# Will this change to a Trainium2 kernel pass its check?

The kernel runs 3 model parts in a row (gemma1b, dsv2, olmo1) on the 8 cores of one Trainium2 chip. It is written with Tile and Bass and kept as a source tree under src/, which a build step joins into one file. The check builds it, runs it in the instruction-level simulator with the race detector on, and compares the outputs with a reference. The source before the change passes.

## The change

~~~diff
--- a/src/dsv2/mlp.py
+++ b/src/dsv2/mlp.py
@@ -13,22 +13,27 @@
         for rows in (slice(32, 64), slice(64, 128)):
             k.pool.wait(k.pool.last)
             k.m["d_zeros"] = k.pool.done(k.nc.gpsimd.memset(k.sb[f"d_hid{g}"][rows, 5, :], 0.0))
+def _a(k, g):
+    c0 = half(g)[1]
+    return k.sb["d_a"][:, :, c0 : c0 + GROUPS[g][1]]
 def up_tile(k, g, j, banks):
     sb, (c0, n), size = k.sb, GROUPS[g], HIDDEN[j][1]
-    for w, bank, out in (("d_gate", banks[0], sb["d_a"]), ("d_up", banks[1], sb[f"d_hid{g}"])):
+    for w, bank, out in (("d_gate", banks[0], _a(k, g)), ("d_up", banks[1], sb[f"d_hid{g}"])):
         t = _product(k, g, j, w, bank)
-        k.dve.wait(t, k.m["r2", half(g)[0]], k.m.get("d_a free") if j == 0 else None, k.m["d_zeros"])
+        k.dve.wait(t, k.m["r2", half(g)[0]], k.m["d_hid", 1] if g == 2 else None, k.m["d_zeros"])
         k.m["d_ab", g] = k.banks.free[bank] = tt(k.dve, out[0:size, j, 0:n], k.banks.acc(bank, size, n), sb["r2"][0:size, c0 : c0 + n], ALU.mult)
-def act(k, g, j0=0, j1=6):
-    sb, n, size = k.sb, GROUPS[g][1], HIDDEN[-1][1]
-    parts = [(slice(0, 128), slice(j0, min(j1, 5)))] * (j0 < 5) + [(slice(0, size), slice(5, 6))] * (j1 == 6)
+def _parts(j0, j1):
+    return [(slice(0, 128), slice(j0, min(j1, 5)))] * (j0 < 5) + [(slice(0, HIDDEN[-1][1]), slice(5, 6))] * (j1 == 6)
+def silu(k, g, j0=0, j1=6):
     k.act.wait(k.m["d_ab", g])
-    for rows, tiles in parts:
-        s = activate(k, sb["d_a"][rows, tiles, 0:n], sb["d_a"][rows, tiles, 0:n], ACT.Silu)
-    k.dve.wait(s)
-    for rows, tiles in parts:
-        hid = sb[f"d_hid{g}"][rows, tiles, :]
-        k.m["d_hid", g] = k.m["d_a free"] = tt(k.dve, hid, sb["d_a"][rows, tiles, 0:n], hid, ALU.mult)
+    for rows, tiles in _parts(j0, j1):
+        a = _a(k, g)[rows, tiles, :]
+        k.m["d_silu", g] = activate(k, a, a, ACT.Silu)
+def product(k, g, j0=0, j1=6):
+    k.dve.wait(k.m["d_silu", g])
+    for rows, tiles in _parts(j0, j1):
+        hid = k.sb[f"d_hid{g}"][rows, tiles, :]
+        k.m["d_hid", g] = tt(k.dve, hid, _a(k, g)[rows, tiles, :], hid, ALU.mult)
 def down(k, g, i, quad, bank, on_act):
     sb, n, src = k.sb, GROUPS[g][1], k.sb[f"d_y_src{g}"]
     y = k.banks.acc(bank, 128, 4 * n).rearrange("p (s t) -> p s t", s=4)
--- a/src/phases/last.py
+++ b/src/phases/last.py
@@ -22,8 +22,9 @@
     out.end_scales(k, 0, 5)
     for j in range(6):
         up(0, j)
-    mlp.act(k, 0)
+    mlp.silu(k, 0)
     up(1, 0)
+    mlp.product(k, 0)
     down(0, 0, 1, 2, 3, banks=(4, 5, 6, 7))
     turn_keys(k, (4, 5), 6, 7)
     inputs.load_values(k, 3, k.m["keys read", 3])
@@ -42,10 +43,11 @@
     up(1, 4)
     up(1, 5)
     out.end_scales(k, 1, 4)
-    mlp.act(k, 1)
+    mlp.silu(k, 1)
+    mlp.product(k, 1)
     act_tables.use(k, "exp")
+    up(2, 0), up(2, 1)
     project.center(k, 4)
-    up(2, 0)
     down(1, 0, 1)
     for i in range(3):
         project.project(k, i, 5)
@@ -54,7 +56,7 @@
     inputs.load_values(k, 4, k.m["rows", "y0_2"].read)
     inputs.load_values(k, 5, k.m["d_y", 1].read)
     project.rotate(k, 4, 5)
-    up(2, 1), up(2, 2)
+    up(2, 2)
     attend.scores(k, 0, 96, 4)
     up(2, 3)
     attend.turn_scores(k, 4, 5, 6)
@@ -68,9 +70,11 @@
     attend.mix(k, 0, 96, 4)
     k.finished.output(k.pool, "y1_0")
     act_tables.use(k, "silu")
-    mlp.act(k, 2, 0, 5)
+    mlp.silu(k, 2, 0, 5)
     up(2, 5)
-    mlp.act(k, 2, 5, 6)
+    mlp.product(k, 2, 0, 5)
+    mlp.silu(k, 2, 5, 6)
+    mlp.product(k, 2, 5, 6)
     down(2, 0, 1)
     o_out.w_o(k, 4)
     down(2, 2)
~~~

## Review

The diff moves the gate products of each group into a column slice of the tile d_a, chosen by half(g)[1], and replaces the wait "d_a free" by one on d_hid of group 1. This look asks where d_a, GROUPS, half, d_hid, d_zeros and the table HIDDEN are defined and used in src/.

~~~text
$ grep -rnE 'd_a\b|GROUPS|\bhalf\(|def half|d_hid|d_zeros|HIDDEN|d_silu|d_ab' src
src/gemma1b/config.py:7:HIDDEN = [(128 * j, min(128, FF - 128 * j)) for j in range(7)]
src/gemma1b/config.py:9:GROUPS, EACH = 3, 16
src/gemma1b/inputs.py:5:from src.gemma1b.config import FF, GROUPS, HIDDEN, KT, PAD, WINDOW
src/gemma1b/inputs.py:21:    k.m["x48"] = [k.stream.load(x48[16 * g : 16 * g + 16, :], x[bass.ds(k.sp_pid * 16 + 128 * g, 16), :]) for g in range(GROUPS)]
src/gemma1b/inputs.py:27:    down, n, full = k.ins["gemma1b_w_down"], HIDDEN[-1][1], min(k1, 6)
src/gemma1b/mlp.py:3:from src.gemma1b.config import EACH, FF, HIDDEN, KT
src/gemma1b/mlp.py:5:    sb, pe, (h0, size), slot = k.sb, k.pe, HIDDEN[j], j % 2
src/gemma1b/mlp.py:18:    sb, (h0, size) = k.sb, HIDDEN[j]
src/gemma1b/mlp.py:28:    sb, size = k.sb, HIDDEN[-1][1]
src/gemma1b/mlp.py:37:    for j in range(len(HIDDEN)):
src/gemma1b/mlp.py:44:        for j, (_, size) in enumerate(HIDDEN):
src/gemma1b/plan.py:2:from src.gemma1b.config import EACH, FF, GROUPS, KT, OWN, PAD
src/gemma1b/plan.py:20:    for g in range(GROUPS):
src/gemma1b/plan.py:24:    for g in range(GROUPS):
src/gemma1b/plan.py:28:    row("D", BLOCK * GROUPS, ("act1", [128, 2, 128], BF))
src/common/consts.py:7:GAINS = [("g_a2", "gemma1b_g_a2", 9), ("g_m", "gemma1b_g_m", 9), ("g_m2", "gemma1b_g_m2", 9), ("d_a", "dsv2_g_a", 16), ("d_c", "dsv2_g_c", 4), ("d_m", "dsv2_g_m", 2), ("o_a", "olmo1_g_a", 16)]
src/common/consts.py:8:def half_swap(width):
src/dsv2/config.py:5:HIDDEN = [(128 * j, min(128, FF - 128 * j)) for j in range(6)]
src/dsv2/config.py:7:GROUPS = ((0, 48), (48, 80), (128, 128))
src/dsv2/config.py:8:def half(g):
src/dsv2/config.py:9:    return divmod(GROUPS[g][0], 128)
src/dsv2/inputs.py:5:from src.dsv2.config import FF, HIDDEN, PAD
src/dsv2/inputs.py:32:        rows = 128 if j < 5 else HIDDEN[5][1]
src/dsv2/mlp.py:3:from src.dsv2.config import FF, GROUPS, HIDDEN, half
src/dsv2/mlp.py:5:    (_, n), (h, c0), h0 = GROUPS[g], half(g), HIDDEN[j][0]
src/dsv2/mlp.py:15:            k.m["d_zeros"] = k.pool.done(k.nc.gpsimd.memset(k.sb[f"d_hid{g}"][rows, 5, :], 0.0))
src/dsv2/mlp.py:17:    sb, (c0, n), size = k.sb, GROUPS[g], HIDDEN[j][1]
src/dsv2/mlp.py:18:    for w, bank, out in (("d_gate", banks[0], sb["d_a"]), ("d_up", banks[1], sb[f"d_hid{g}"])):
src/dsv2/mlp.py:20:        k.dve.wait(t, k.m["r2", half(g)[0]], k.m.get("d_a free") if j == 0 else None, k.m["d_zeros"])
src/dsv2/mlp.py:21:        k.m["d_ab", g] = k.banks.free[bank] = tt(k.dve, out[0:size, j, 0:n], k.banks.acc(bank, size, n), sb["r2"][0:size, c0 : c0 + n], ALU.mult)
src/dsv2/mlp.py:23:    sb, n, size = k.sb, GROUPS[g][1], HIDDEN[-1][1]
src/dsv2/mlp.py:25:    k.act.wait(k.m["d_ab", g])
src/dsv2/mlp.py:27:        s = activate(k, sb["d_a"][rows, tiles, 0:n], sb["d_a"][rows, tiles, 0:n], ACT.Silu)
src/dsv2/mlp.py:30:        hid = sb[f"d_hid{g}"][rows, tiles, :]
src/dsv2/mlp.py:31:        k.m["d_hid", g] = k.m["d_a free"] = tt(k.dve, hid, sb["d_a"][rows, tiles, 0:n], hid, ALU.mult)
src/dsv2/mlp.py:33:    sb, n, src = k.sb, GROUPS[g][1], k.sb[f"d_y_src{g}"]
src/dsv2/mlp.py:35:    k.pe.wait(k.m["d_down"], k.m["d_hid", g], k.banks.free[bank])
src/dsv2/mlp.py:39:            t = mm(k, y[:, s, :], sb["d_down"][:, j, 128 * m : 128 * m + 128], sb[f"d_hid{g}"][:, j, :], j == 0, j == 5, mark=j == 5)
src/dsv2/mlp.py:49:    sb, (c0, n) = k.sb, GROUPS[g]
src/dsv2/plan.py:2:from src.dsv2.config import FF, GROUPS, PAD
(45 lines in all)
~~~

GROUPS in src/dsv2/config.py line 7 with half at lines 8-9 gives slices 0:48, 48:128 and 0:128, so group 2 covers both earlier slices; the d_a definition did not show. This look follows the hunk of src/dsv2/mlp.py: what do the readers and writers of d_a and d_hid wait on?

~~~text
$ cat -n src/dsv2/mlp.py | sed -n '1,65p'
1	from src.common.kit import ACT, ALU
2	from src.common.ops import act_copy, activate, copy, mm, tt
3	from src.dsv2.config import FF, GROUPS, HIDDEN, half
4	def _product(k, g, j, w, bank):
5	    (_, n), (h, c0), h0 = GROUPS[g], half(g), HIDDEN[j][0]
6	    k.pe.wait(k.m["d_pad"], k.m[w], k.m["xg", h], k.banks.free[bank])
7	    for kt in range(16):
8	        t = mm(k, k.banks.acc(bank, 128, n), k.sb[w][:, FF * kt + h0 : FF * kt + h0 + 128], k.sb[f"xg{h}"][:, kt // 2, 128 * (kt % 2) + c0 : 128 * (kt % 2) + c0 + n],
9	               kt == 0, kt == 15, mark=kt == 15)
10	    return t
11	def zero_rows(k):
12	    for g in range(3):
13	        for rows in (slice(32, 64), slice(64, 128)):
14	            k.pool.wait(k.pool.last)
15	            k.m["d_zeros"] = k.pool.done(k.nc.gpsimd.memset(k.sb[f"d_hid{g}"][rows, 5, :], 0.0))
16	def up_tile(k, g, j, banks):
17	    sb, (c0, n), size = k.sb, GROUPS[g], HIDDEN[j][1]
18	    for w, bank, out in (("d_gate", banks[0], sb["d_a"]), ("d_up", banks[1], sb[f"d_hid{g}"])):
19	        t = _product(k, g, j, w, bank)
20	        k.dve.wait(t, k.m["r2", half(g)[0]], k.m.get("d_a free") if j == 0 else None, k.m["d_zeros"])
21	        k.m["d_ab", g] = k.banks.free[bank] = tt(k.dve, out[0:size, j, 0:n], k.banks.acc(bank, size, n), sb["r2"][0:size, c0 : c0 + n], ALU.mult)
22	def act(k, g, j0=0, j1=6):
23	    sb, n, size = k.sb, GROUPS[g][1], HIDDEN[-1][1]
24	    parts = [(slice(0, 128), slice(j0, min(j1, 5)))] * (j0 < 5) + [(slice(0, size), slice(5, 6))] * (j1 == 6)
25	    k.act.wait(k.m["d_ab", g])
26	    for rows, tiles in parts:
27	        s = activate(k, sb["d_a"][rows, tiles, 0:n], sb["d_a"][rows, tiles, 0:n], ACT.Silu)
28	    k.dve.wait(s)
29	    for rows, tiles in parts:
30	        hid = sb[f"d_hid{g}"][rows, tiles, :]
31	        k.m["d_hid", g] = k.m["d_a free"] = tt(k.dve, hid, sb["d_a"][rows, tiles, 0:n], hid, ALU.mult)
32	def down(k, g, i, quad, bank, on_act):
33	    sb, n, src = k.sb, GROUPS[g][1], k.sb[f"d_y_src{g}"]
34	    y = k.banks.acc(bank, 128, 4 * n).rearrange("p (s t) -> p s t", s=4)
35	    k.pe.wait(k.m["d_down"], k.m["d_hid", g], k.banks.free[bank])
36	    for s in range(4):
37	        m = 2 * (4 * quad + s) + i
38	        for j in range(6):
39	            t = mm(k, y[:, s, :], sb["d_down"][:, j, 128 * m : 128 * m + 128], sb[f"d_hid{g}"][:, j, :], j == 0, j == 5, mark=j == 5)
40	    lane = k.act if on_act else k.dve
41	    lane.wait(t)
42	    out = src[:, 4 * quad : 4 * quad + 4, i, :]
43	    e = k.banks.free[bank] = act_copy(k, out, y) if on_act else copy(k.dve, out, y)
44	    k.m["d_y part", g, i, quad] = e
45	    if i and quad:
46	        parts = [k.m["d_y part", g, a, b] for a in (0, 1) for b in (0, 1)]
47	        k.m["d_y", g] = k.exchange.scatter(sb[f"d_y_dst{g}"][:], src[:], "R p S i t -> S p R i t", after=parts)
48	def finish(k, g, bank):
49	    sb, (c0, n) = k.sb, GROUPS[g]
50	    y = k.banks.acc(bank, 128, 2 * n)
51	    k.pe.wait(k.m["d_y", g], k.banks.free[bank])
52	    for r in range(8):
53	        t = mm(k, y, k.c["ident"], sb[f"d_y_dst{g}"][:, r, :, :], r == 0, r == 7, mark=r == 7)
54	    k.dve.wait(t)
55	    cols, y = slice(c0, c0 + n), y.rearrange("p (i t) -> p i t", i=2)
56	    k.m["y1b", g] = k.banks.free[bank] = tt(k.dve, sb["y1b"][:, :, cols], y, sb["x2"][:, :, cols], ALU.add)
~~~

Lines 18-31 show DVE writing d_a and d_hid, ACT applying Silu in place, and DVE multiplying after that, but no d_a size. Line 7 of src/dsv2/config.py makes d_a columns 48:128 and 0:128 live. The grep listed src/dsv2/plan.py with GROUPS. This look asks what width d_a has and who lies beside it.

~~~text
$ cat -n src/dsv2/plan.py | sed -n '1,60p'
1	from src.common.kit import BF, F32
2	from src.dsv2.config import FF, GROUPS, PAD
3	def place(k):
4	    row = k.sb.row
5	    row("C", 0, ("d_wq", [128, 9, 384], BF), ("d_wkv", [128, 9, 192], BF), ("d_lift", [128, 4, 512], BF), ("d_wo", [128, 16, 256], BF),
6	        ("d_down", [128, 6, 2048], BF))
7	    row("C", 27264, ("d_wq_raw", [128, 16, 384], BF), ("d_wkv_raw", [128, 16, 192], BF))
8	    row("A", 0, ("d_gate", [128, 16 * FF + PAD], BF), ("d_up", [128, 16 * FF + PAD], BF))
9	    at = row("D", 43712, *((f"yr{h}", [128, 8, 11, 16], BF) for h in (0, 1)),
10	             *((f"kvT{h}", [128, 512], BF) for h in (0, 1)), *((f"kv_src{h}", [128, 64], BF) for h in (0, 1)),
11	             *((f"k_raw{h}", [128, 128], BF) for h in (0, 1)))
12	    at = row("D", at, ("qn", [128, 2, 256], BF), ("q_raw", [128, 256], BF), ("q_rot", [128, 256], BF), ("d_t1", [128, 128], F32),
13	        ("d_t2", [128, 128], F32), ("d_cosT", [128, 256], BF), ("d_sinT", [128, 256], BF), ("d_mix_src", [128, 2, 128], BF),
14	        ("k_rot", [128, 256], BF), ("kn", [128, 2, 256], BF), ("fold", [128, 384], F32))
15	    assert k.sb.at["fold"] == 58304 and at <= 60096
16	    row("D", 60096, ("x2", [128, 2, 256], F32))
17	    row("D", 0, ("lat_sq0", [128, 4, 128], BF), ("lat_r0", [128, 128], F32), ("d_prob0", [128, 2, 128], F32), ("d_probn0", [128, 2, 128], BF),
18	        ("d_probT0", [128, 2, 128], BF), ("d_v", [128, 2, 256], BF), ("d_mix0", [128, 8, 2, 128], BF))
19	    row("D", 8704, ("lat_sq1", [128, 4, 128], BF), ("lat_r1", [128, 128], F32), ("d_probn1", [128, 2, 256], BF), ("d_probT1", [128, 2, 256], BF))
20	    row("D", 13312, ("d_mix1", [128, 8, 2, 128], BF))
21	    row("D", 17408, ("xg1", [128, 8, 258], BF), ("d_prob1", [128, 2, 256], F32))
22	    row("D", 27136, ("xg0", [128, 8, 258], BF), ("xg_src", [128, 2, 258], BF))
23	    row("D", 12288, ("x2_sq", [128, 2, 256], BF))
24	    row("D", 0, ("r2", [128, 256], F32), ("d_a", [128, 6, 128], BF))
25	    row("D", 3584, ("y1_tok", [128, 2, 256], BF), *((f"d_hid{g}", [128, 6, n], BF) for g, (_, n) in enumerate(GROUPS)), ("y1b", [128, 2, 256], BF))
26	    row("D", 8704, *((f"d_y_src{g}", [128, 8, 2, n], BF) for g, (_, n) in enumerate(GROUPS)))
27	    for g, place_ in enumerate((58560, 43712, 32768)):
28	        row("D", place_, (f"d_y_dst{g}", [128, 8, 2, GROUPS[g][1]], BF))
~~~

Line 24 gives d_a 128 columns, so slices 0:48 and 48:128 fit without overlap; lines 9-28 show many D tenants. The diff also moves up(2, 1) ahead of project.center in src/phases/last.py. This look asks which banks each up, down, project and attend call takes, and in what order they stand.

~~~text
$ cat -n src/phases/last.py | sed -n '1,80p'
1	from src.common import act_tables
2	from src.common.warm import warm
3	from src.dsv2 import mlp, out, rows
4	from src.gemma1b import finish
5	from src.olmo1 import attend, inputs, project
6	from src.olmo1 import out as o_out
7	from src.phases.keys import turn_keys
8	from src.phases.mlp import UP
9	def stream_for_olmo1(k):
10	    for i in range(3):
11	        for k0 in (0, 8):
12	            inputs.load_projection(k, i, k0, k0 + 8, ())
13	    inputs.load_values(k, 2, k.m["keys read", 2])
14	def dsv2_mlp_and_olmo1(k):
15	    up = lambda g, j: mlp.up_tile(k, g, j, UP[j % 2])
16	    def down(g, *quads, banks=(0, 1, 2, 3)):
17	        for n in quads:
18	            mlp.down(k, g, n // 2, n % 2, banks[n], n % 2 == 1)
19	    act_tables.use(k, "silu")
20	    out.start_scales(k, 0)
21	    warm(k, 8, 0)
22	    out.end_scales(k, 0, 5)
23	    for j in range(6):
24	        up(0, j)
25	    mlp.act(k, 0)
26	    up(1, 0)
27	    down(0, 0, 1, 2, 3, banks=(4, 5, 6, 7))
28	    turn_keys(k, (4, 5), 6, 7)
29	    inputs.load_values(k, 3, k.m["keys read", 3])
30	    up(1, 1)
31	    turn_keys(k, (4, 5), 8, 9)
32	    up(1, 2)
33	    up(1, 3)
34	    mlp.finish(k, 0, 6)
35	    project.send(k)
36	    finish.rows(k, 2, (4, 5))
37	    turn_keys(k, (6, 7), 10, 11)
38	    out.start_scales(k, 1)
39	    for part in (0, 1):
40	        inputs.load_values(k, part, k.m["keys read", part + 4])
41	    inputs.load_wo(k, k.m["y1b", 0])
42	    up(1, 4)
43	    up(1, 5)
44	    out.end_scales(k, 1, 4)
45	    mlp.act(k, 1)
46	    act_tables.use(k, "exp")
47	    project.center(k, 4)
48	    up(2, 0)
49	    down(1, 0, 1)
50	    for i in range(3):
51	        project.project(k, i, 5)
52	    project.token_scales(k, 4)
53	    down(1, 2, 3)
54	    inputs.load_values(k, 4, k.m["rows", "y0_2"].read)
55	    inputs.load_values(k, 5, k.m["d_y", 1].read)
56	    project.rotate(k, 4, 5)
57	    up(2, 1), up(2, 2)
58	    attend.scores(k, 0, 96, 4)
59	    up(2, 3)
60	    attend.turn_scores(k, 4, 5, 6)
61	    attend.softmax(k, 5, 6)
62	    mlp.finish(k, 1, 7)
63	    for name in ("y0_0", "y0_1", "y0_2"):
64	        k.finished.output(k.sp, name)
65	    up(2, 4)
66	    rows.rows(k, 0, 7)
67	    attend.turn_probs(k, 5, 6)
68	    attend.mix(k, 0, 96, 4)
69	    k.finished.output(k.pool, "y1_0")
70	    act_tables.use(k, "silu")
71	    mlp.act(k, 2, 0, 5)
72	    up(2, 5)
73	    mlp.act(k, 2, 5, 6)
74	    down(2, 0, 1)
75	    o_out.w_o(k, 4)
76	    down(2, 2)
77	    o_out.rows(k, 5)
78	    down(2, 3)
79	    warm(k, 12, 7)
80	    mlp.finish(k, 2, 6)
~~~

Against the order of lines 47-57, the diff moves up(2, 1) ahead of project.center, down(1, 0, 1) and three project calls; banks come through UP, imported at line 8. Lines 9-28 of src/dsv2/plan.py show row "D". This look asks where UP is set, and which tiles of other plans, and which dsv2 tiles, are placed in rows.

~~~text
$ grep -rnE '^UP\b|UP =|row\("|def row|k\.sb = |class Kit|def wait\(|class Banks|class Lane|class .*:$' src
src/olmo1/plan.py:4:    row("B", 0, ("o_kT", [128, 96, 128], BF), ("o_w", [128, 16, 768], BF))
src/olmo1/plan.py:5:    row("C", 0, ("o_keys", [128, 4, 16, 128], BF))
src/olmo1/plan.py:6:    at = row("C", 0, ("o_v0", [128, 64, 128], BF), ("y1T", [128, 8, 2, 48], BF), ("o_c", [128, 16, 48], BF), ("o_sq", [128, 16, 48], BF),
src/olmo1/plan.py:9:    row("D", 36864, ("o_v1", [128, 16, 128], BF))
src/olmo1/plan.py:10:    at = row("D", 46272, ("o_v2", [128, 16, 128], BF), ("o_wo", [128, 16, 256], BF))
src/olmo1/plan.py:12:    at = row("D", 40960, ("o_e", [96, 128], F32), ("o_p", [96, 128], BF), ("o_pT", [128, 96], BF), ("o_qk", [128, 4, 48], BF),
src/olmo1/plan.py:15:    row("D", 25600, ("o_cg", [128, 16, 48], BF))
src/olmo1/plan.py:16:    row("D", 31232, ("o_s", [128, 96], F32))
src/olmo1/out.py:12:def rows(k, bank):
src/gemma1b/plan.py:6:    row("A", 0, ("x_tok", [128, 3, 1152], BF), ("xT", [128, 9, 384], BF), ("w_k", [128, 9, 256], BF), ("w_v", [128, 9, 256], BF),
src/gemma1b/plan.py:8:    row("B", 0, ("w_gate", [128, KT * FF + PAD], BF), ("w_up", [128, KT * FF + PAD], BF), ("w_down", [128, 7, 1152], BF))
src/gemma1b/plan.py:9:    row("C", 22656, ("junk", [128, 3, 1152], BF), ("x48", [48, 1152], BF))
src/gemma1b/plan.py:10:    at = row("D", 0, ("mask", [128, 2, 384], BF), ("cos", [128, 3, 128], BF), ("sin", [128, 3, 128], BF), ("head_gains", [1, 512], BF),
src/gemma1b/plan.py:15:    at = row("D", at, ("mix_src", [128, 8, 2, 24], BF), ("mix", [128, 8, 2, 24], BF), ("cos_q", [128, 2, 128], BF), ("sin_q", [128, 2, 128], BF))
src/gemma1b/plan.py:17:    at = row("D", 32768, ("xo", [128, KT, OWN], BF), ("x1", [128, KT, OWN], F32))
src/gemma1b/plan.py:19:        at = row("D", at, (f"nsq{slot}", [128, KT, EACH], BF), (f"yg{slot}", [128, KT, EACH], F32), (f"x1g{slot}", [128, KT, EACH], F32))
src/gemma1b/plan.py:21:        at = row("D", at, (f"h_src{g}", [128, KT, EACH], BF), (f"yr_src{g}", [128, KT + 2, EACH], BF))
src/gemma1b/plan.py:22:    at = row("D", at, ("y0_tok", [16, 1152], BF))
src/gemma1b/plan.py:25:        row("D", BLOCK * g, (f"hT{g}", [128, 8, KT, EACH], BF), (f"hid{g}", [128, 7, 128], BF), (f"y_src{g}", [128, 8, KT, EACH], BF),
src/gemma1b/plan.py:27:    row("D", BLOCK * 2 + 2304 + 1792, ("gate2", [128, 7, 128], BF))
src/gemma1b/plan.py:28:    row("D", BLOCK * GROUPS, ("act1", [128, 2, 128], BF))
src/gemma1b/finish.py:27:def rows(k, g, banks):
src/phases/mlp.py:5:UP = ((0, 2), (1, 3))
src/common/finished.py:1:class Finished:
src/common/kit.py:14:class Kit:
src/common/arena.py:5:class Arena:
src/common/arena.py:27:    def row(self, zone, at, *items):
src/common/banks.py:2:class Banks:
src/common/stream.py:4:class Stream:
src/common/lanes.py:1:class Mark:
src/common/lanes.py:4:class Lane:
src/common/lanes.py:14:    def wait(self, *marks):
src/common/consts.py:24:class Batch:
src/common/ops.py:27:def rowmax(k, out, a):
src/common/exchange.py:4:class Exchange:
src/common/softmax.py:3:def row_softmax(k, name, parts, scale):
src/dsv2/rows.py:2:def rows(k, tile, bank):
src/dsv2/plan.py:5:    row("C", 0, ("d_wq", [128, 9, 384], BF), ("d_wkv", [128, 9, 192], BF), ("d_lift", [128, 4, 512], BF), ("d_wo", [128, 16, 256], BF),
src/dsv2/plan.py:7:    row("C", 27264, ("d_wq_raw", [128, 16, 384], BF), ("d_wkv_raw", [128, 16, 192], BF))
src/dsv2/plan.py:8:    row("A", 0, ("d_gate", [128, 16 * FF + PAD], BF), ("d_up", [128, 16 * FF + PAD], BF))
(54 lines in all)
~~~

UP is ((0, 2), (1, 3)) at src/phases/mlp.py line 5, so up(2, 0) takes banks 0 and 2 and up(2, 1) takes banks 1 and 3. The grep also pointed to Lane in src/common/lanes.py. The changed wait names an old mark for each j of group 2: how do wait and marks count, and can an old count fail?

~~~text
$ cat -n src/common/lanes.py | sed -n '1,60p'
1	class Mark:
2	    def __init__(self, sem, value):
3	        self.sem, self.value = sem, value
4	class Lane:
5	    def __init__(self, tc, eng, name):
6	        self.eng, self.name = eng, name
7	        self.sem = tc.alloc_semaphore(f"lane_{name}")
8	        self.count, self.seen = 0, {}
9	    def done(self, inst):
10	        inst.then_inc(self.sem, 1)
11	        self.count += 1
12	        self.last = Mark(self.sem, self.count)
13	        return self.last
14	    def wait(self, *marks):
15	        want = {}
16	        for m in flat(marks):
17	            if m.value > max(want.get(id(m.sem), (0,))[0], self.seen.get(id(m.sem), 0)):
18	                want[id(m.sem)] = (m.value, m.sem)
19	        for key, (value, sem) in want.items():
20	            self.eng.wait_ge(sem, value)
21	            self.seen[key] = value
22	def flat(marks):
23	    for m in marks:
24	        if m is None:
25	            continue
26	        if isinstance(m, (list, tuple)):
27	            yield from flat(m)
28	        else:
29	            yield m
~~~

Lines 9-21 show one semaphore per lane, raised by one per mark, with waits on values not yet seen, so an old mark stays valid. Open now is up(1, 0) writing d_a columns 48:128 while silu(0) works on columns 0:48. This look asks where lib/concourse decides which bytes two strided accesses share.

~~~text
$ grep -rnE '(def|class|fn) .*([Rr]ace|overlap|Overlap|interval|conflict)' lib/concourse
(library or docs, not printed)
~~~

The grep did not show how strided accesses are compared; it pointed to lib/concourse/race_detector.pyi, whose lines 41-54 name race classes, a PSUM bank conflict among them. This look asks whether the detector there tracks exact bytes or a bounding range, which decides columns 0:48 against 48:128 of d_a.

~~~text
$ cat -n lib/concourse/race_detector.pyi | sed -n '1,80p'
(library or docs, not printed)
~~~

The stub imports AccessFootprint from memory_access_tracker; the lines read did not show byte exactness. From that import, this look asks how AccessFootprint records a strided pattern and compares two of them.

~~~text
$ grep -rnE 'AccessFootprint|stride|exact|bounding|intersect|disjoint' lib/concourse/memory_access_tracker.pyi
(library or docs, not printed)
~~~

Line 44 of the stub memory_access_tracker.pyi gives, for an access that is not flat, a base with strides in bytes inside a partition, so byte-exact comparison is likely. Open are banks 1 and 3, taken by up(2, 1) ahead of project.center(k, 4). This look, from that call in last.py, asks which banks and marks center, project, token_scales and rotate use.

~~~text
$ cat -n src/olmo1/project.py | sed -n '1,75p'
1	from src.common.kit import ALU, BF, F32
2	from src.common.norms import column_sums, over_tiles, over_tokens, squares
3	from src.common.ops import copy, mm, rsqrt, stt, ts, tt
4	def prepare(k):
5	    sb, dve = k.sb, k.dve
6	    temp = sb.tiny("o_rot_t", [128, 128], F32)
7	    dve.wait(k.m["consts"], k.m["gains"])
8	    a = ts(dve, temp[:], k.c["ident"], k.g["cos"], ALU.mult)
9	    dve.wait(a)
10	    k.m["o_rot"] = stt(dve, sb.tiny("o_rot", [128, 128], BF)[:], k.c["swap128"], k.g["sin"], temp[:], ALU.mult, ALU.add)
11	    k.pool.wait(k.pool.last)
12	    k.m["ones_f"] = k.pool.done(k.nc.gpsimd.memset(sb.tiny("ones_f", [128, 1], F32)[:], 1.0))
13	def send(k):
14	    k.m["y1T"] = k.exchange.gather(k.sb["y1T"][:], k.sb["y1b"][:, :, 0:48], "R p m t -> S p R m t", after=[k.m["y1b", 0]])
15	def center(k, bank):
16	    sb, y = k.sb, k.sb["y1T"][:].rearrange("p r m t -> p (r m) t")
17	    mean, t = column_sums(k, bank, [y[:, j, :] for j in range(16)], sb["over2048"][:], [k.m["y1T"], k.m["over2048"]])
18	    k.dve.wait(k.m["y1T"], t)
19	    k.m["o_c"] = k.banks.free[bank] = tt(k.dve, sb["o_c"][:], y, over_tiles(mean, 16), ALU.subtract)
20	    k.dve.wait(k.m["o_c"])
21	    k.m["o_cg"] = tt(k.dve, sb["o_cg"][:], sb["o_c"][:], over_tokens(k.g["o_a"], 48), ALU.mult)
22	    k.m["o_sq"] = squares(k, sb["o_c"][:], k.m["o_c"], sb["o_sq"][:])
23	def project(k, i, bank):
24	    out = k.banks.acc(bank, 128, 288).rearrange("p (t b) -> p t b", t=6)
25	    k.pe.wait(k.m["o_cg"], k.m["o_w", i], k.banks.free[bank] if i == 0 else None)
26	    for part in (2 * i, 2 * i + 1):
27	        for j in range(16):
28	            k.m["o_qkv"] = mm(k, out[:, part, :], k.sb["o_w"][:, j, 128 * part : 128 * part + 128], k.sb["o_cg"][:, j, :], j == 0, j == 15, mark=j == 15)
29	def token_scales(k, bank):
30	    sb = k.sb
31	    scale = sb.tiny("o_scale", [128, 48], F32)
32	    var, t = column_sums(k, bank, [sb["o_sq"][:, j, :] for j in range(16)], sb["over2048"][:], [k.m["o_sq"]])
33	    k.act.wait(t)
34	    k.m["o_scale"] = k.banks.free[bank] = rsqrt(k, scale[:], scale[:], var, 1.0, sb["eps"][:])
35	def rotate(k, bank, qkv_bank):
36	    sb, dve = k.sb, k.dve
37	    qkv = k.banks.acc(qkv_bank, 128, 288).rearrange("p (t b) -> p t b", t=6)
38	    dve.wait(k.m["o_qkv"], k.m["o_scale"], k.m["rows", "y0_2"].read)
39	    a = tt(dve, sb["o_qk"][:], qkv[:, 0:4, :], over_tiles(sb["o_scale"][:], 4), ALU.mult)
40	    k.m["o_vT"] = k.banks.free[qkv_bank] = tt(dve, sb["o_vT"][:].rearrange("p (h b) -> p h b", h=2), qkv[:, 4:6, :], over_tiles(sb["o_scale"][:], 2), ALU.mult)
41	    k.pe.wait(a, k.m["o_rot"], k.banks.free[bank])
42	    rot = k.banks.acc(bank, 128, 192)
43	    t = mm(k, rot, sb["o_rot"][:], sb["o_qk"][:].rearrange("p a b -> p (a b)"), True, True, mark=True)
44	    dve.wait(t)
45	    k.m["o_q"] = copy(dve, sb["o_q"][:], rot[:, 0:96])
46	    dve.wait(k.m["o_q"])
47	    k.m["o_qxk"] = k.banks.free[bank] = tt(dve, sb["o_qxk"][:], sb["o_q"][:], rot[:, 96:192], ALU.mult)
~~~

Project.py answers: center takes bank 4 and waits on y1T marks, project bank 5, token_scales bank 4, rotate banks 4 and 5; banks 1 and 3 do not appear there. Lines 20 and 46 show DVE waiting on its own mark. The diff deletes act and "d_a free": does another line of src/ use them, or already define silu, product, _a or _parts?

~~~text
$ grep -rnE 'mlp\.act\(|d_a free|"d_a"|def (silu|product|_a|_parts|activate|acc)\(|import .*\b(act|silu|product)\b|mlp\.(product|silu)|(import|def|class) .*[Mm]odule|globals\(|exec\(' src
src/phases/last.py:25:    mlp.act(k, 0)
src/phases/last.py:45:    mlp.act(k, 1)
src/phases/last.py:71:    mlp.act(k, 2, 0, 5)
src/phases/last.py:73:    mlp.act(k, 2, 5, 6)
src/common/banks.py:7:    def acc(self, b, n, cols, first=0):
src/common/consts.py:7:GAINS = [("g_a2", "gemma1b_g_a2", 9), ("g_m", "gemma1b_g_m", 9), ("g_m2", "gemma1b_g_m2", 9), ("d_a", "dsv2_g_a", 16), ("d_c", "dsv2_g_c", 4), ("d_m", "dsv2_g_m", 2), ("o_a", "olmo1_g_a", 16)]
src/common/ops.py:8:def activate(k, out, in_, func, scale=1.0, bias=None, accum=None):
src/dsv2/mlp.py:18:    for w, bank, out in (("d_gate", banks[0], sb["d_a"]), ("d_up", banks[1], sb[f"d_hid{g}"])):
src/dsv2/mlp.py:20:        k.dve.wait(t, k.m["r2", half(g)[0]], k.m.get("d_a free") if j == 0 else None, k.m["d_zeros"])
src/dsv2/mlp.py:27:        s = activate(k, sb["d_a"][rows, tiles, 0:n], sb["d_a"][rows, tiles, 0:n], ACT.Silu)
src/dsv2/mlp.py:31:        k.m["d_hid", g] = k.m["d_a free"] = tt(k.dve, hid, sb["d_a"][rows, tiles, 0:n], hid, ALU.mult)
src/dsv2/plan.py:24:    row("D", 0, ("r2", [128, 256], F32), ("d_a", [128, 6, 128], BF))
src/dsv2/fold.py:10:    sb, dve, g = k.sb, k.dve, k.g["d_a"]
src/build.py:5:modules may use the same name. Not supported: "import *", imports of src modules inside a function, look-ups of a
src/build.py:6:module's names by string (globals(), getattr on a module), assignments to another module's names.
src/build.py:19:def path_of(module):
src/build.py:43:class Module:
src/build.py:53:                sys.exit(f"{path_of(name)}:{n.lineno}: import src modules at the top of the file, by full path")
~~~

The grep showed mlp.act called at four lines of last.py, all replaced by the diff, "d_a free" set and read in mlp.py alone, no earlier definition of the new names, and same names allowed by src/build.py lines 5-6. It pointed to activate in src/common/ops.py line 8. Do activate, tt and mm each return a fresh lane mark?

~~~text
$ cat -n src/common/ops.py | sed -n '1,60p'
1	from src.common.kit import ACT, X
2	def mm(k, out, lhsT, rhs, start, stop, mark=False):
3	    inst = k.nc.tensor.matmul(out, lhsT=lhsT, rhs=rhs, start=start, stop=stop)
4	    return k.pe.done(inst) if mark else None
5	def turn(k, out, in_, ident, mark=False):
6	    inst = k.nc.tensor.transpose(out, in_, ident)
7	    return k.pe.done(inst) if mark else None
8	def activate(k, out, in_, func, scale=1.0, bias=None, accum=None):
9	    kw = {} if bias is None else {"bias": bias}
10	    return k.act.done(k.nc.scalar.activation(out, in_, func, scale=scale, accum_out=accum, **kw))
11	def act_copy(k, out, in_, scale=1.0):
12	    return activate(k, out, in_, ACT.Copy, scale=scale)
13	def tt(lane, out, a, b, op):
14	    return lane.done(lane.eng.tensor_tensor(out=out, in0=a, in1=b, op=op))
15	def ts(lane, out, a, s1, op0, s2=None, op1=None):
16	    if op1 is None:
17	        return lane.done(lane.eng.tensor_scalar(out=out, in0=a, scalar1=s1, scalar2=None, op0=op0))
18	    return lane.done(lane.eng.tensor_scalar(out=out, in0=a, scalar1=s1, scalar2=s2, op0=op0, op1=op1))
19	def stt(lane, out, a, s, b, op0, op1):
20	    return lane.done(lane.eng.scalar_tensor_tensor(out=out, in0=a, scalar=s, in1=b, op0=op0, op1=op1))
21	def rsqrt(k, out, log, a, scale, eps):
22	    t = activate(k, log, a, ACT.Ln, scale=scale, bias=eps)
23	    k.act.wait(t)
24	    return activate(k, out, log, ACT.Exp, scale=-0.5)
25	def copy(lane, out, a):
26	    return lane.done(lane.eng.tensor_copy(out=out, in_=a))
27	def rowmax(k, out, a):
28	    return k.dve.done(k.nc.vector.reduce_max(out=out, in_=a, axis=X))
~~~

Lines 2-14 of src/common/ops.py show that activate and tt always return a fresh lane mark, mm only with mark set. The dependencies that were read close; banks.py, arena.py and the byte comparison of the race detector were not read and stay open at low weight. Does the check confirm that the changed kernel passes?

## Verdict

1. The change gives groups 0 and 1 d_a columns 0:48 and 48:128, splits act into silu and product, and moves up(2, 1) before project.center. Width 128 (plan.py 24) holds both slices.
2. Before, "d_a free" ordered the first DVE write of d_a by groups 1 and 2 after the product of the group before. Now up(1, 0) may run during silu(0), on disjoint columns. This weighs most: memory_access_tracker.pyi 44 gives byte strides for an access that is not flat, so exact comparison is likely; it stays open, weighed low.
3. Group 2 overwrites both slices. Its wait on d_hid of group 1 covers product(1), which waits on silu(1); DVE's single counting semaphore (lanes.py 9-21) puts product(0) earlier. The mark exists, since product(1) precedes up(2, 0).
4. silu waits on d_ab of its own group, and product on d_silu, so d_hid's up writes precede the product. For group 2, silu(5, 6) follows up(2, 5). d_zeros is still waited on.
5. up(2, 1) takes banks 1 and 3 (UP). center and token_scales take 4, project 5, rotate 4 and 5; down(1) takes 0-3 later and waits on banks.free. banks.py itself was not read.
6. No cycle appears: product(0) waits on ACT, and ACT on earlier DVE marks.
7. Removed names have no other user in src/. Passing is likely.

Forecast: passes.

## The check

~~~text
tile_stack_gemma1b_dsv2_olmo1.py: 47 modules, 1626 lines
Relative error of output 0 in the simulator: 4.993e-03
Relative error of output 1 in the simulator: 6.619e-03
Relative error of output 2 in the simulator: 7.562e-03
1 passed
~~~

## What the pass rests on

The check passed, so the open point of byte exactness did not fire; safety likely rests on the column offset c0 in _a, as up(1, 0) no longer comes after DVE's wait for the Silu of group 0. The grep for row pointed to src/common/arena.py. This look asks how tiles are allocated there.

~~~text
$ cat -n src/common/arena.py | sed -n '1,50p'
1	from concourse import mybir
2	BASE = 16512
3	ZONES = {"CONST": (0, 8192), "A": (8192, 46080), "B": (54272, 49152), "C": (103424, 47232), "D": (150656, 62176)}
4	SIZE = {mybir.dt.bfloat16: 2, mybir.dt.float32: 4}
5	class Arena:
6	    def __init__(self, nc):
7	        self.nc, self.tensors, self.tiny_at = nc, {}, ZONES["CONST"][0]
8	        self.at = {}
9	        self.used = set()
10	        nc.alloc_sbuf_tensor("arena", [128, sum(size for _, size in ZONES.values()) // 2], mybir.dt.bfloat16)
11	    def put(self, name, shape, dtype, zone, at):
12	        size = SIZE[dtype]
13	        for n in shape[1:]:
14	            size *= n
15	        start, room = ZONES[zone]
16	        assert at % 32 == 0 and at + size <= room, (name, zone, at, size, room)
17	        self.at[name] = at
18	        self.tensors[name] = self.nc.alloc_sbuf_tensor_at(name, list(shape), dtype, offset=BASE + start + at)
19	        return self.tensors[name]
20	    def tiny(self, name, shape, dtype):
21	        size = SIZE[dtype]
22	        for n in shape[1:]:
23	            size *= n
24	        at, self.tiny_at = self.tiny_at, self.tiny_at + (size + 31) // 32 * 32
25	        self.used.add(name)
26	        return self.put(name, shape, dtype, "CONST", at)
27	    def row(self, zone, at, *items):
28	        for name, shape, dtype in items:
29	            size = SIZE[dtype]
30	            for n in shape[1:]:
31	                size *= n
32	            self.put(name, shape, dtype, zone, at)
33	            at += (size + 31) // 32 * 32
34	        return at
35	    def __getitem__(self, name):
36	        self.used.add(name)
37	        return self.tensors[name]
~~~

Arena.py lines 10-19 place each tile by nc.alloc_sbuf_tensor_at at a fixed offset; lane marks likely carry the order for d_a. This patch sets the column offset of _a to 0, so that groups 0 and 1 share columns 0:48 again. Does the race detector report it?

The column offset c0 in _a keeps group 1 in columns 48:128 of d_a, away from columns 0:48 of group 0. With offset 0, the DVE write of up(1, 0) lands on bytes that ACT reads and writes in silu(0). That DVE write waits on the PE product, r2 and d_zeros, none of which was seen to wait on silu(0), and product(0) with its d_silu wait comes later on DVE. The race detector should report an unordered DVE and ACT pair on d_a.

~~~diff
--- a/src/dsv2/mlp.py
+++ b/src/dsv2/mlp.py
@@ -14,7 +14,7 @@
             k.pool.wait(k.pool.last)
             k.m["d_zeros"] = k.pool.done(k.nc.gpsimd.memset(k.sb[f"d_hid{g}"][rows, 5, :], 0.0))
 def _a(k, g):
-    c0 = half(g)[1]
+    c0 = 0
     return k.sb["d_a"][:, :, c0 : c0 + GROUPS[g][1]]
 def up_tile(k, g, j, banks):
     sb, (c0, n), size = k.sb, GROUPS[g], HIDDEN[j][1]
~~~

Data race: the run likely stops with a RaceCondition on d_a, between the ACT Silu of group 0 in silu and the DVE multiplication of group 1 in up_tile, in src/dsv2/mlp.py.

~~~text
tile_stack_gemma1b_dsv2_olmo1.py: 47 modules, 1626 lines
E   concourse.bass_interp.WorkerRaceCondition: Worker process crashed during simulation: 1 (exit code 1), 2 (exit code 1), 3 (exit code 1), 4 (exit code 1), 5 (exit code 1), 6 (exit code 1), 7 (exit code 1), 8 (exit code 1)
E   Worker 1 raised bass_rust.RaceCondition: Single-core race (core 0)
E   WRITE(timed_kernel/d_a_202) without proper synchronization with prior op WRITE(timed_kernel/d_a_202) which is Activation instruction #125, but this WRITE is only synchronized with Activation instructions through #124.
E   Prior Instruction I-2846 : ACT Activation wait:S[lane_dve]>=234 out=[dt.bfloat16@timed_kernel/d_a_202_set:[[768, 128], [128, 5], [1, 48]]] in=[dt.bfloat16@timed_kernel/d_a_202_set:[[768, 128], [128, 5], [1, 48]], 0, 1, 0] func=ActivationFunctionType.Silu  update:S[lane_act]++1 layer=timed_kernel
E   Current Instruction I-2866 : DVE TensorTensor wait:S[lane_pe]>=198 out=[dt.bfloat16@timed_kernel/d_a_202_set:[[768, 128], [1, 80]]] in=[dt.float32@bank0_set:[[512, 128], [1, 80]], dt.float32@timed_kernel/r2_201_set+48:[[256, 128], [1, 80]]] op=AluOpType.mult  update:S[lane_dve]++1 layer=timed_kernel
E   Prior WRITE AP: PhysicalAccessPattern(ap=[[768, 128], [128, 5], [1, 48]], offset=0, dtype=dt.bfloat16, dynamic_ap_info=None, memref='timed_kernel/d_a_202', memsetref='timed_kernel/d_a_202_set', shape_register=None, bass_ap=None)
E   Current WRITE AP: PhysicalAccessPattern(ap=[[768, 128], [1, 80]], offset=0, dtype=dt.bfloat16, dynamic_ap_info=None, memref='timed_kernel/d_a_202', memsetref='timed_kernel/d_a_202_set', shape_register=None, bass_ap=None)
E   Shadow view of prior WRITE:1720
E   Shadow view of current WRITE:1725
E   Prior Instruction Traceback:
E     File "test_sim_stack_gemma1b_dsv2_olmo1.py", line 1161, in test_tile_stack_gemma1b_dsv2_olmo1
E       _rtest()
E     File "test_sim_stack_gemma1b_dsv2_olmo1.py", line 867, in test_tile_stack_gemma1b_dsv2_olmo1
E       _ret = tile_stack_gemma1b_dsv2_olmo1_kernel(tc, ins, outs)
E     File "src/main.py:26, in tile_stack_gemma1b_dsv2_olmo1_kernel
E       schedule__run(k)
E     File "src/schedule.py:10, in schedule__run
E       phases_last__dsv2_mlp_and_olmo1(k)
E     File "src/phases/last.py:25, in phases_last__dsv2_mlp_and_olmo1
E       dsv2_mlp__silu(k, 0)
E     File "src/dsv2/mlp.py:31, in dsv2_mlp__silu
E       k.m["d_silu", g] = common_ops__activate(k, a, a, common_kit__ACT.Silu)
E     File "src/common/ops.py:10, in common_ops__activate
E       return k.act.done(k.nc.scalar.activation(out, in_, func, scale=scale, accum_out=accum, **kw))
E   Current Instruction Traceback:
E     File "test_sim_stack_gemma1b_dsv2_olmo1.py", line 1161, in test_tile_stack_gemma1b_dsv2_olmo1
E       _rtest()
E     File "test_sim_stack_gemma1b_dsv2_olmo1.py", line 867, in test_tile_stack_gemma1b_dsv2_olmo1
E       _ret = tile_stack_gemma1b_dsv2_olmo1_kernel(tc, ins, outs)
E     File "src/main.py:26, in tile_stack_gemma1b_dsv2_olmo1_kernel
E       schedule__run(k)
E     File "src/schedule.py:10, in schedule__run
E       phases_last__dsv2_mlp_and_olmo1(k)
E     File "src/phases/last.py:26, in phases_last__dsv2_mlp_and_olmo1
E       up(1, 0)
E     File "src/phases/last.py:15, in <lambda>
E       up = lambda g, j: dsv2_mlp__up_tile(k, g, j, phases_mlp__UP[j % 2])
E     File "src/dsv2/mlp.py:24, in dsv2_mlp__up_tile
E       k.m["d_ab", g] = k.banks.free[bank] = common_ops__tt(k.dve, out[0:size, j, 0:n], k.banks.acc(bank, size, n), sb["r2"][0:size, c0 : c0 + n], common_kit__ALU.mult)
E     File "src/common/ops.py:14, in common_ops__tt
E       return lane.done(lane.eng.tensor_tensor(out=out, in0=a, in1=b, op=op))
E   caused by RuntimeError: in instruction I-2866: OpDebugInfo(OpDebugInfoData { op_name: None, tensorizer_id: None, filename: Some("tile_stack_gemma1b_dsv2_olmo1.py"), lineno: Some(289), bass_funcname: Some("common_ops__tt"), kernel_name: Some("test_tile_stack_gemma1b_dsv2_olmo1:timed_kernel"), 
E   (The other workers' errors are in this exception's `raised`, and on stderr.)
1 failed
~~~

## Why

In src/dsv2/mlp.py, _a gives group 0 columns 0:48 of d_a and group 1 columns 48:128. The DVE write of up(1, 0) to d_a and the ACT Silu of silu(0) thus touch different bytes, though product(0), with its DVE wait on d_silu, now comes after up(1, 0). With c0 set to 0, the run stopped with a RaceCondition on d_a: the DVE write was synchronized with ACT only through #124, while the Silu was #125. That run does not isolate group 2's wait on d_hid of group 1 or the move of up(2, 1). In these three versions, d_a held when DVE waited for group 0's Silu before group 1's first write or the two groups used separate columns, and failed when neither was so.

Read before the verdict: src/dsv2/mlp.py:1-65, src/dsv2/plan.py:1-60, src/phases/last.py:1-80, src/common/lanes.py:1-60, lib/concourse/race_detector.pyi:1-80, src/olmo1/project.py:1-75, src/common/ops.py:1-60.
